# Will this change to a Trainium2 kernel pass its check?

The kernel runs 3 model parts in a row (tinyllama, hgrn, minicpm2) on the 8 cores of one Trainium2 chip. It is written with Tile and Bass and kept as a source tree under src/, which a build step joins into one file. The check builds it, runs it in the instruction-level simulator with the race detector on, and compares the outputs with a reference. The source before the change passes.

## The change

~~~diff
--- a/src/schedule.py
+++ b/src/schedule.py
@@ -14,7 +14,7 @@
 GROUPS = (
     ("mixA", "mixB", "xg1A", "xg1 sums A", "mixC", "xg1B", "xg1 sums B", "xg1C", "xg1 sums C"),
     (
-        "part1A", "y0A", "y0 sums A", "part1B", "part1C", "y0B", "y0 sums B", "zA", "y0C", "y0 sums C", "zB", "xg2A",
+        "part1A", "y0A", "part1B", "y0 sums A", "part1C", "y0B", "y0 sums B", "zA", "y0C", "y0 sums C", "zB", "xg2A",
         "xg2 sums A", "zT", "xg2T", "xg2 sums T", "xg2B", "xg2 sums B", "zD", "part2T", "x3",
     ),
     ("xg2D", "xg2 sums D", "part2B", "m", "x4", "part2D", "part2A", "y2"),
@@ -34,8 +34,7 @@
         cx.stream = Stream(cx, LOADS)
         with tc.manual_schedule(engines=ORDERED):
             start(cx)
-            tinyllama(cx)
-            minicpm2(cx, hgrn(cx))
+            minicpm2(cx, hgrn(cx, tinyllama(cx)))
             cx.exchange.finish()
 def start(cx):
     consts.warm(cx)
@@ -56,6 +55,7 @@
     some(woven, 1)
     vectors.turn(cx)
     gates.prepare(cx)
+    matmul.keep_warm(cx, 2560, 3)
     a, b, c = (project1.run(cx, chunk, n) for n, chunk in enumerate(ALL))
     cx.stream.hold(some(a, 1))
     cx.stream.feed("wgu1", count=2)
@@ -63,7 +63,10 @@
     some(b, 3)
     up, scale = mlp1.up_by_rows(cx, A, (3, 4, 5)), mlp1.row(cx, A)
     cx.stream.hold(some(up, 1))
-    cx.stream.feed("wgu1", "wd1", "wg2", "wp2")
+    cx.stream.depth = 4
+    cx.stream.feed("wgu1", "wd1")
+    cx.stream.depth = 3
+    cx.stream.feed("wg2", "wp2")
     go(b)
     some(up, 6)
     some(scale, 1)
@@ -89,10 +92,10 @@
     cx.stream.hold(last)
     some(summed, 1)
     p2.finish_gates(cx, 3)
-    go(summed)
-def hgrn(cx):
+    return summed
+def hgrn(cx, summed):
     cx.stream.feed("wgu2_rest", "wd2")
-    go(mlp1.down(cx, B, DOWN))
+    go(mlp1.down(cx, B, DOWN), summed)
     for piece in (4, 5):
         p2.finish_gates(cx, piece)
     go(mlp1.down(cx, C, DOWN))
~~~

## Review

The diff alters src/schedule.py: the GROUPS order, the tinyllama to hgrn hand-over, a keep_warm call and the stream depth. Question: what do the lines around these hunks define, which generators are woven, and where do the feeds and holds stand?

~~~text
$ cat -n src/schedule.py | sed -n '1,80p'
1	from concourse import bass, mybir
2	from src.common import arena, consts, matmul, vectors
3	from src.common.chunks import A, ALL, B, BODY, C, TAIL
4	from src.common.ctx import BF16, F32, Ctx
5	from src.common.exchange import Exchange
6	from src.common.stream import Stream
7	from src.common.weave import run as go, some
8	from src.tinyllama import plan as p1, inputs, qkv as qkv1, attention, project as project1, mlp as mlp1, finish as finish1
9	from src.hgrn import plan as p2, gates, scan, project as project2, mlp as mlp2, finish as finish2
10	from src.minicpm2 import plan as p3, cache, qkv as qkv3, scores, mix, project as project3, mlp as mlp3, finish as finish3
11	LOADS = vectors.LOADS + p1.LOADS + p2.LOADS + p3.LOADS
12	BUFFERS = consts.BUFFERS + p1.BUFFERS + p2.BUFFERS + p3.BUFFERS + [b for load in LOADS for b in load.buffers()]
13	EXCHANGES = p1.EXCHANGES | p2.EXCHANGES | p3.EXCHANGES
14	GROUPS = (
15	    ("mixA", "mixB", "xg1A", "xg1 sums A", "mixC", "xg1B", "xg1 sums B", "xg1C", "xg1 sums C"),
16	    (
17	        "part1A", "y0A", "y0 sums A", "part1B", "part1C", "y0B", "y0 sums B", "zA", "y0C", "y0 sums C", "zB", "xg2A",
18	        "xg2 sums A", "zT", "xg2T", "xg2 sums T", "xg2B", "xg2 sums B", "zD", "part2T", "x3",
19	    ),
20	    ("xg2D", "xg2 sums D", "part2B", "m", "x4", "part2D", "part2A", "y2"),
21	)
22	UP, DOWN = (6, 0, 1, 2), (3, 4, 5)
23	ORDERED = {getattr(mybir.EngineType, e) for e in ("PE", "Activation", "DVE", "Pool", "SP")}
24	def run(tc, ins, outs):
25	    places = arena.solve(BUFFERS)
26	    with tc.tile_pool(name="arena", bufs=1) as sbuf, tc.psum_pool(name="banks", bufs=1) as psum:
27	        cx = Ctx(tc, dict(ins), outs, sbuf, psum, places)
28	        owned = bass.ds((cx.pid % 6) * 256, 256)
29	        for name in ("hgrn_w_o", "minicpm2_w_o"):
30	            cx.ins[name + "_own"] = cx.ins[name][:, owned]
31	        for name in vectors.OWNED:
32	            cx.ins[name + "_own"] = cx.ins[name][owned]
33	        cx.ins["tinyllama_x_own"] = cx.ins["tinyllama_x"][:, bass.ds(cx.pid * 256, 256)]
34	        cx.stream = Stream(cx, LOADS)
35	        with tc.manual_schedule(engines=ORDERED):
36	            start(cx)
37	            tinyllama(cx)
38	            minicpm2(cx, hgrn(cx))
39	            cx.exchange.finish()
40	def start(cx):
41	    consts.warm(cx)
42	    consts.identity(cx, "ident", BF16)
43	    consts.identity(cx, "ident32", F32)
44	    inputs.load(cx)
45	    cx.stream.feed("vec_rows", "wo1")
46	    cx.stream.feed("wgu1", count=4)
47	    cx.stream.feed("x_own", "own_rows", "bias_o")
48	    cx.stream.feed("wgu1", count=3)
49	    cx.stream.depth = 3
50	    cx.exchange = Exchange(cx, [[(name, EXCHANGES[name]) for name in group] for group in GROUPS])
51	def tinyllama(cx):
52	    consts.build(cx)
53	    qkv1.prepare(cx)
54	    matmul.keep_warm(cx, 7168, 4)
55	    woven = attention.run(cx)
56	    some(woven, 1)
57	    vectors.turn(cx)
58	    gates.prepare(cx)
59	    a, b, c = (project1.run(cx, chunk, n) for n, chunk in enumerate(ALL))
60	    cx.stream.hold(some(a, 1))
61	    cx.stream.feed("wgu1", count=2)
62	    go(a, woven)
63	    some(b, 3)
64	    up, scale = mlp1.up_by_rows(cx, A, (3, 4, 5)), mlp1.row(cx, A)
65	    cx.stream.hold(some(up, 1))
66	    cx.stream.feed("wgu1", "wd1", "wg2", "wp2")
67	    go(b)
68	    some(up, 6)
69	    some(scale, 1)
70	    some(up, 3)
71	    go(scale)
72	    scale = mlp1.row(cx, B)
73	    some(up, 2)
74	    some(scale, 1)
75	    some(up, 2)
76	    go(scale, up)
77	    up, scale = mlp1.up(cx, B, UP), mlp1.row(cx, C)
78	    some(up, 1)
79	    some(c, 3)
80	    some(up, 1)
~~~

The lines show GROUPS passed to Exchange at line 50, the Stream made at 34, depth 3 set at 49. The lines after 80, holding the end of tinyllama, are not yet seen. Question: what do the remaining lines of src/schedule.py run after the hand-over, and which other holds and feeds follow?

~~~text
$ cat -n src/schedule.py | sed -n '80,150p'
80	    some(up, 1)
81	    go(c, up)
82	    cx.stream.feed("wgu2")
83	    go(mlp1.down(cx, A, DOWN))
84	    some(scale, 1)
85	    up, summed = mlp1.up(cx, C, UP, scale), finish1.reduce(cx, A, 3)
86	    for piece in range(3):
87	        last = some(up, 1)
88	        p2.finish_gates(cx, piece)
89	    cx.stream.hold(last)
90	    some(summed, 1)
91	    p2.finish_gates(cx, 3)
92	    go(summed)
93	def hgrn(cx):
94	    cx.stream.feed("wgu2_rest", "wd2")
95	    go(mlp1.down(cx, B, DOWN))
96	    for piece in (4, 5):
97	        p2.finish_gates(cx, piece)
98	    go(mlp1.down(cx, C, DOWN))
99	    gated, summed = gates.run(cx, A, (6, 0, 1, 2, 4)), finish1.reduce(cx, B, 5)
100	    some(gated, 2)
101	    some(summed, 1)
102	    some(gated, 1)
103	    go(summed, gated, scan.run(cx, A, [A]))
104	    stored = finish1.store(cx, A, (3, 5))
105	    some(stored, 2)
106	    go(finish1.reduce(cx, C, 3))
107	    gated = gates.run(cx, B, (6, 0, 1, 2, 4))
108	    cx.stream.hold(some(gated, 1))
109	    cx.stream.feed("wq3", "k_past")
110	    go(gated, scan.run(cx, B, [B]))
111	    a, sent, scale = project2.run(cx, A, A, 3), scan.run(cx, C, [TAIL, BODY]), mlp2.row(cx, A)
112	    some(a, 2)
113	    gated = gates.run(cx, C, (5, 6, 0, 1, 2))
114	    some(gated, 2)
115	    go(a, gated)
116	    some(sent, 1)
117	    qkv3.prepare(cx)
118	    go(stored, finish1.store(cx, B, (3, 5)))
119	    some(scale, 1)
120	    up = mlp2.up(cx, A, (3, 4), scale)
121	    some(up, 2)
122	    projected, turning = project2.run(cx, TAIL, C, 6), cache.turn(cx, (2, 5))
123	    cx.stream.hold(some(projected, 1))
124	    cx.stream.feed("v_past", "wp3")
125	    b, few, scale = project2.run(cx, B, B, 5), mlp2.few(cx, TAIL, (0, 1)), mlp2.row(cx, B, False)
126	    go(projected, up)
127	    some(b, 2)
128	    some(few, 1)
129	    go(b, sent)
130	    some(turning, 2)
131	    go(few)
132	    some(turning, 7)
133	    go(finish2.reduce(cx, TAIL, TAIL, 6), turning)
134	    some(scale, 1)
135	    up = mlp2.up(cx, B, (3, 4), scale)
136	    some(up, 2)
137	    go(finish1.store(cx, C, (0, 1)))
138	    return up
139	def minicpm2(cx, b):
140	    asking, scored, mixed = qkv3.run(cx), scores.run(cx), mix.run(cx)
141	    cx.stream.hold(some(asking, 1))
142	    d = project2.run(cx, BODY, C, 6)
143	    some(d, 2)
144	    go(asking)
145	    cx.stream.feed("wgu3")
146	    some(scored, 1)
147	    go(d, b, scored)
148	    cx.stream.feed("wd3")
149	    go(mlp2.down(cx, B, (4, 5, 7)), mixed)
150	    scale = mlp2.row(cx, BODY)
~~~

Lines 85 to 99 of src/schedule.py show finish1.reduce(cx, A, 3) now unfinished while mlp1.down(cx, B, DOWN) with banks (3, 4, 5) runs, so bank 3 may be shared. Question: where are reduce, down, go, some, hold, feed, keep_warm and the Exchange class with its methods defined?

~~~text
$ grep -rnE 'def (reduce|down|run|some|hold|feed|keep_warm|reduced|finish|send|receive|bank|place|psum|up_by_rows)\b|class (Exchange|Stream|Ctx)|y0 sums|"part1' src
src/minicpm2/mix.py:5:def run(cx):
src/minicpm2/mlp.py:24:def down(cx):
src/minicpm2/project.py:6:def run(cx):
src/minicpm2/finish.py:4:def run(cx):
src/minicpm2/scores.py:4:def run(cx):
src/minicpm2/qkv.py:24:def run(cx):
src/schedule.py:17:        "part1A", "y0A", "y0 sums A", "part1B", "part1C", "y0B", "y0 sums B", "zA", "y0C", "y0 sums C", "zB", "xg2A",
src/schedule.py:24:def run(tc, ins, outs):
src/common/ctx.py:5:class Ctx:
src/common/ctx.py:25:    def bank(self, shape, dtype, ring):
src/common/stream.py:15:class Stream:
src/common/stream.py:21:    def feed(self, *names, count=None):
src/common/stream.py:26:    def hold(self, instruction):
src/common/weave.py:1:def run(*stages):
src/common/weave.py:5:def some(stage, units):
src/common/matmul.py:9:def keep_warm(cx, columns, bank):
src/common/exchange.py:10:class Exchange:
src/common/exchange.py:43:    def finish(self):
src/common/exchange.py:45:    def hold(self, instruction):
src/common/exchange.py:50:    def send(self, name, parts, form="repeat"):
src/tinyllama/mlp.py:21:def up_by_rows(cx, chunk, ring):
src/tinyllama/mlp.py:49:def down(cx, chunk, ring):
src/tinyllama/mlp.py:52:        cx.exchange.free_sources("part1A")
src/tinyllama/mlp.py:53:    part = cx.tile("part1", [128, 8, 2, n], BF16)
src/tinyllama/mlp.py:60:    cx.exchange.send("part1" + chunk.name, [(recv[:], part[:].rearrange("p s m t -> p s (m t)"), "R p S f -> S p R f")], form="rearrange")
src/tinyllama/project.py:4:def run(cx, chunk, bank):
src/tinyllama/plan.py:14:    ("part1", 4096, "downA", "gatesB", 2), ("recv1A", 4096, "upA", "upC"), ("recv1B", 4096, "upA", "gatesA"), ("recv1C", 4096, "upA", "gatesA"),
src/tinyllama/plan.py:61:        "part1": [("recv1", c.name, every, BF16)],
src/tinyllama/plan.py:63:        "y0 sums ": [("sums_all", "y0" + c.name, [8, c.n], F32)],
src/tinyllama/finish.py:4:def reduce(cx, chunk, bank):
src/tinyllama/attention.py:9:def run(cx):
src/tinyllama/attention.py:118:    def send(self, copy):
src/build.py:181:    def place(name):
src/hgrn/gates.py:8:def run(cx, chunk, banks):
src/hgrn/mlp.py:22:def down(cx, part, ring):
src/hgrn/project.py:5:def run(cx, chunk, whole, bank):
src/hgrn/finish.py:4:def reduce(cx, part, whole, bank):
src/hgrn/scan.py:3:def run(cx, chunk, parts):
~~~

The grep pointed to src/common/exchange.py lines 10, 43, 45 and 50 and showed a free_sources call for part1A at line 52 of src/tinyllama/mlp.py. Question: does send check the order of names against GROUPS, and how do the semaphores and waits count each exchange?

~~~text
$ cat -n src/common/exchange.py | sed -n '1,80p'
1	from concourse import mybir
2	from concourse.replica_groups import get_cc_xor_peer_info
3	from src.common.ctx import F32
4	GROUPS = [list(range(8))]
5	ARMS = 256
6	FROM_ALL = "recv3"
7	SLOTS = 64
8	LOOSE = 6
9	ROWS = "R p f -> S p R f"
10	class Exchange:
11	    def __init__(self, cx, groups):
12	        self.cx, self.groups, self.at, self.todo, self.unread = cx, groups, -1, [], {}
13	        self._open_next()
14	    def _open_next(self):
15	        self.at += 1
16	        if self.at == len(self.groups):
17	            return
18	        cx, group = self.cx, self.groups[self.at]
19	        self.todo = [name for name, _ in group]
20	        self._settle()
21	        landing = [self._landing(*tile) for _, tiles in group for tile in tiles]
22	        slots = SLOTS if self.at == 0 else 2 * len(group)
23	        self.opening = cx.tc.collective(replica_groups=GROUPS, shared_outs=landing, sems=slots, stream=f"group{self.at % 2}")
24	        self.cc = self.opening.__enter__()
25	        self.free = list(self.cc.sems)
26	    def _landing(self, buffer, chunk, shape, dtype):
27	        tile = self.cx.tile(buffer, shape, dtype, chunk)
28	        if buffer == FROM_ALL:
29	            self.cx.nc.gpsimd.memset(tile[:], 0.0)
30	        return tile[:]
31	    def _sent(self, name):
32	        assert self.todo.pop(0) == name, name
33	        if not self.todo:
34	            self.opening.__exit__(None, None, None)
35	            self._open_next()
36	    def _settle(self, loose=LOOSE):
37	        self.free_sources(*list(self.unread)[: max(len(self.unread) - loose, 0)])
38	    def free_sources(self, *names):
39	        for name in names:
40	            if name in self.unread:
41	                cc, slot, count, sources = self.unread.pop(name)
42	                cc.wait_inc(slot, count, acquire_for_writing=sources, block_collective=True)
43	    def finish(self):
44	        self._settle(0)
45	    def hold(self, instruction):
46	        cx = self.cx
47	        gate = cx.nc.gpsimd.memset(cx.tile("tiny", [1, 1], F32)[:], 0.0)
48	        how = mybir.DependencyInfo(mybir.DependencyClass.Sync, mybir.DependencyReason.DATA)
49	        cx.tc.add_manual_dep(gate.ins, instruction.ins.name, how, reason="one exchange after the other")
50	    def send(self, name, parts, form="repeat"):
51	        assert self.todo[0] == name, (self.todo, name)
52	        self._settle()
53	        cc, arrived, read = self.cc, self.free.pop(), self.free.pop()
54	        total = 0
55	        for dst, src, pattern in parts:
56	            total += cc.remote_dma_broadcast_einops(dst, src, remote_sem=arrived, local_sem=read, **{form: pattern})
57	        cc.wait_inc(arrived, total, acquire=[dst for dst, _, _ in parts])
58	        count = len(parts) * self.cx.nc.gpsimd.remote_dma_broadcast_local_sem_inc
59	        self.unread[name] = (cc, read, count, [src for _, src, _ in parts])
60	        self._sent(name)
61	    def send_192(self, name, full, half, sent_full, sent_half):
62	        self.send(name, [(full, sent_full, ROWS), (half[0:64, 1:9], sent_half, ROWS), (half[64:128, 0:8], sent_half, ROWS)])
63	    def send_words(self, name, dst, src):
64	        self.send(name, [(dst[:].bitcast(F32), src[:].bitcast(F32), ROWS)])
65	    def send_to_rank0(self, name, parts):
66	        assert self.todo[0] == name, (self.todo, name)
67	        cx, cc, arrived = self.cx, self.cc, [self.free.pop() for _ in parts]
68	        for arm in cx.tc.SwitchCoreId([mybir.EngineType.Pool], n=ARMS):
69	            rank = arm.logical % 8
70	            peer = _route(arm, rank, 0)
71	            for (_, slot, src, senders), slots in zip(parts, arrived):
72	                if rank < senders:
73	                    cc.remote_dma(slot(rank), src, remote_sem=slots, pid=peer.peer_pid, routing_id=peer.peer_routing_id, dma_engine_mask=peer.peer_dma_mask)
74	            if rank == 0:
75	                for (dst, _, _, senders), slots in zip(parts, arrived):
76	                    engines = sum(bin(_route(arm, r, 0).peer_dma_mask).count("1") for r in range(senders))
77	                    cc.wait_inc(slots, engines, acquire=[dst])
78	        self._sent(name)
79	def _route(arm, sender, receiver):
80	    return get_cc_xor_peer_info(arm.logical - arm.logical % 8 + sender, sender ^ receiver, node_id_4=arm.node_id_4)
~~~

The grep also placed reduce at line 4 of src/tinyllama/finish.py, the stage that line 99 and the moved go(summed) concern. Question: where does reduce yield, which exchange does it send after each yield, and how does it use its bank argument?

~~~text
$ cat -n src/tinyllama/finish.py | sed -n '1,45p'
1	from concourse import mybir
2	from src.common import residual, transpose
3	from src.common.ctx import ACT, BF16
4	def reduce(cx, chunk, bank):
5	    nc, n = cx.nc, chunk.n
6	    y = cx.tile("y0", [128, 2, n], BF16, chunk.name)
7	    residual.reduce_received(cx, cx["recv1" + chunk.name], cx["xn1" + chunk.name][:], y[:], (bank,))
8	    residual.gather(cx, chunk, y, "y0")
9	    sq = cx.tile("sq", [128, 2, n], BF16, "y0" + chunk.name)
10	    nc.scalar.activation(out=sq[:], in_=y[:], func=ACT.Square)
11	    yield
12	    residual.send_sums(cx, chunk, "y0")
13	    yield
14	def store(cx, chunk, ring):
15	    nc, every = cx.nc, cx["y0_all" + chunk.name]
16	    rows = cx.tile("y0_rows", [128, 2, 8, 128], BF16)
17	    for half, copy in enumerate((nc.vector.tensor_copy, nc.scalar.copy)):
18	        ps = cx.bank([128, 8, 128], BF16, ring)
19	        for i in range(8):
20	            transpose.to_bank(cx, ps[:, i, :], [(0, every[:, 4 * half + i // 2, (i % 2) * 128 : (i % 2) * 128 + 128])])
21	        copy(rows[:, half], ps[:])
22	        yield
23	    for arm in cx.tc.SwitchCoreId([mybir.EngineType.SP], n=128):
24	        if arm.logical % 8 == 0:
25	            nc.sync.dma_start(out=cx.outs[0][chunk.lo : chunk.lo + 128], in_=rows[:].rearrange("p h i c -> p (h i c)"))
26	    yield
~~~

The grep placed down at line 49 of src/tinyllama/mlp.py with its free_sources call at 52 and its send at 60. Question: where does down yield, and when does free_sources wait relative to the send of part1A?

~~~text
$ cat -n src/tinyllama/mlp.py | sed -n '1,62p'
1	from src.common import glu, matmul, norm, pipeline
2	from src.common.chunks import C
3	from src.common.ctx import ALU, BF16, F32
4	from src.tinyllama.config import D, KT
5	from src.tinyllama.plan import join_end
6	W = "wgu1"
7	def _tiles(i):
8	    return [(0, 640)] if i == 5 else [(0, i * 128), (1, 768 + i * 128)]
9	def row(cx, chunk):
10	    return norm.gathered_row(cx, cx["sums_allxg1" + chunk.name][:], D, "row2", (7,), chunk.name)
11	def _hidden(cx, chunk):
12	    hid = cx.tile("hid1", [128, 6, chunk.n], BF16, chunk.name)
13	    cx.nc.gpsimd.memset(hid[64:128, 5, :], 0.0)
14	    return hid
15	def _gated(cx, i, ps, row, hid):
16	    if i == 4:
17	        glu.gated(cx, ps[:, 0:1], row[:], hid[:, 4:5, :])
18	        glu.gated_split(cx, ps[:, 1, 0], row[:], hid[0:64, 5, :])
19	    else:
20	        glu.gated(cx, ps[:], row[:], hid[:, i : i + 2, :])
21	def up_by_rows(cx, chunk, ring):
22	    x, n = cx["xg1_all" + chunk.name], chunk.n
23	    hid = _hidden(cx, chunk)
24	    banks = [cx.bank([128, 2, 2, n], F32, (bank,)) for bank in ring]
25	    for k in range(KT):
26	        rhs = x[:, k // 2, (k % 2) * n : (k % 2) * n + n]
27	        join_end(cx, k)
28	        for i in range(6):
29	            tiles = _tiles(i)
30	            for side, at in tiles:
31	                start, stop = k == 0 and i % 2 == side == 0, k == KT - 1 and i % 2 == 1 and side == tiles[-1][0]
32	                last = cx.nc.tensor.matmul(banks[i // 2][:, i % 2, side], lhsT=cx.stream.ktile(W, k)[:, at : at + 128], rhs=rhs, start=start, stop=stop)
33	        yield last
34	    for i, ps in zip((0, 2, 4), banks):
35	        _gated(cx, i, ps, cx["row2" + chunk.name], hid)
36	def up(cx, chunk, ring, scale=()):
37	    x, n = cx["xg1_all" + chunk.name], chunk.n
38	    hid = _hidden(cx, chunk)
39	    ktiles = [(k, x[:, k // 2, (k % 2) * n : (k % 2) * n + n]) for k in range(KT)]
40	    for i in (0, 2, 4):
41	        ps = cx.bank([128, 2, 2, n], F32, ring)
42	        for j in range(2):
43	            for side, at in _tiles(i + j):
44	                last = matmul.accumulate(cx, [(ps[:, j, side], lambda k, at=at: cx.stream.ktile(W, k)[:, at : at + 128])], ktiles)
45	        for _ in scale:
46	            pass
47	        _gated(cx, i, ps, cx["row2" + chunk.name], hid)
48	        yield last
49	def down(cx, chunk, ring):
50	    hid, n = cx["hid1" + chunk.name], chunk.n
51	    if chunk is C:
52	        cx.exchange.free_sources("part1A")
53	    part = cx.tile("part1", [128, 8, 2, n], BF16)
54	    def weights(s, m, k):
55	        at = s * 256 + m * 128
56	        return cx.stream.ktile("wd1", k)[:, at : at + 128]
57	    used = [hid, *cx.stream.arrived["wd1"]]
58	    pipeline.sums(cx, "down1", [128, 2, n], ring, 8, [(k, hid[:, k, :]) for k in range(6)], weights, used, (part, lambda s: part[:, s]))
59	    recv = cx["recv1" + chunk.name]
60	    cx.exchange.send("part1" + chunk.name, [(recv[:], part[:].rearrange("p s m t -> p s (m t)"), "R p S f -> S p R f")], form="rearrange")
61	    yield
~~~

Line 51 of exchange.py asserts the order; finish.py 11-13 leaves one unit in summed, mlp.py 60-61 sends part1B before its yield. Hazards: bank 3 and sums tile under down, bank 3 under keep_warm, unread slot counts, and depth 4 on an ordered queue. Question: what does depth govern in stream.py, found from line 34 of schedule.py?

~~~text
$ cat -n src/common/stream.py | sed -n '1,75p'
1	from concourse import mybir
2	from src.common.ctx import BF16
3	RING = 6
4	class Load:
5	    def __init__(self, name, first, last, pieces, aside=False):
6	        self.name, self.first, self.last, self.pieces, self.aside = name, first, last, pieces, aside
7	    def buffers(self):
8	        out = []
9	        for i, (shape, *_) in enumerate(self.pieces):
10	            size = 2
11	            for n in shape[1:]:
12	                size *= n
13	            out.append((f"{self.name}.{i}", size, self.first, self.last))
14	        return out
15	class Stream:
16	    def __init__(self, cx, loads):
17	        self.cx, self.turn, self.gate, self.depth = cx, 0, None, RING
18	        self.loads = {load.name: load for load in loads}
19	        self.arrived = {load.name: [] for load in loads}
20	        self.ring = [cx.tc.alloc_semaphore(f"weights{i}") for i in range(RING)]
21	    def feed(self, *names, count=None):
22	        for name in names:
23	            todo = self.loads[name].pieces[len(self.arrived[name]) :]
24	            for shape, fill, *prepare in todo[:count]:
25	                self._start(name, shape, fill, *prepare)
26	    def hold(self, instruction):
27	        self.gate = instruction
28	    def _start(self, name, shape, fill, prepare=None):
29	        cx, aside = self.cx, self.loads[name].aside
30	        if aside:
31	            semaphore, queue = cx.tc.alloc_semaphore(f"aside {name}{len(self.arrived[name])}"), cx.nc.scalar
32	        else:
33	            semaphore, queue = self.ring[self.turn % self.depth], cx.nc.sync
34	            self.turn += 1
35	        tile = cx.tile(f"{name}.{len(self.arrived[name])}", shape, BF16)
36	        parts = fill(cx.ins, tile)
37	        if prepare is not None:
38	            prepare(cx.nc, tile)
39	        with cx.tc.tile_critical(name="load", done={(semaphore, 16 * len(parts)): [tile]}):
40	            section = cx.tc.active_crit_inst
41	            for dst, src in parts:
42	                queue.dma_start(out=dst, in_=src).then_inc(semaphore, 16)
43	        if self.gate is not None and not aside:
44	            how = mybir.DependencyInfo(mybir.DependencyClass.Sync, mybir.DependencyReason.DATA)
45	            cx.tc.add_manual_dep(section, self.gate.ins.name, how, reason="weights held for an exchange")
46	            self.gate = None
47	        self.arrived[name].append(tile)
48	    def ktile(self, name, k, *more):
49	        for tile in [tile for load in (name, *more) for tile in self.arrived[load]]:
50	            if k < tile.shape[1]:
51	                return tile[:, k, :]
52	            k -= tile.shape[1]
53	        raise IndexError((name, k))
54	def by_columns(w, width=512):
55	    return [(at, w[:, at : at + width]) for at in range(0, w.shape[1], width)]
56	def by_ktiles(count, columns, chunk, parts):
57	    def piece(k, n):
58	        def fill(ins, t):
59	            out = []
60	            for at, src in parts(ins):
61	                src = src.rearrange("(kt p) n -> p kt n", p=128)[:, k : k + n]
62	                out.append((t[:, :, at : at + src.shape[2]], src))
63	            return out
64	        return [128, n, columns], fill
65	    return [piece(k, min(chunk, count - k)) for k in range(0, count, chunk)]
~~~

Depth sets the modulus that picks one of six semaphores (stream.py 33), and a tile_critical with a done mapping wraps each load on nc.sync (39-42), so a changed modulus decides which loads share a count. Question: which code in lib/concourse defines tile_critical and handles done, and what does it do for a reused semaphore?

~~~text
$ grep -rnE 'def tile_critical|\bdone\b.*(sem|tile|crit)|crit.*\bdone\b|done_sem|outstanding.*sem|reus.*semaphore|semaphore.*reus' lib/concourse
(library or docs, not printed)
~~~

The grep pointed to lib/concourse/tile_rust.pyi, where tile_critical is declared at line 849; it did not show the rule for a reused semaphore. Question: do the stub and its comment there say whether a second section counting on the same semaphore waits for the first, or is refused?

~~~text
$ cat -n lib/concourse/tile_rust.pyi | sed -n '845,915p'
(library or docs, not printed)
~~~

Lines 849 to 855 of that stub gave only a signature, so the rule for a semaphore named by two sections was not shown. The depth hazard from stream.py 33 and 39 stays open. Question: do the pages in docs state what a second tile_critical with a done entry on the same semaphore waits for?

~~~text
$ grep -rnE 'done=|`done`|tile_critical.*semaphore|semaphore.*tile_critical' docs
(library or docs, not printed)
~~~

Docs 02-tile.md line 147 says values in done count from a section's entry and that sections may share a semaphore, which supports a changed modulus. Now the sources: y0 sums A moves after part1B, so exchange.py 36-42 frees it later. Question: which phases in tinyllama/plan.py, lines 10-66, bound part1, sq, y0 and the sums tiles?

~~~text
$ cat -n src/tinyllama/plan.py | sed -n '6,68p'
6	    ("junk", 4096, "in", "attn"), ("h1", 12288, "in", "attn"),
7	    ("gain32", 64, "in", "attn"), ("wide", 1536, "in", "attn"), ("table", 1536, "in", "attn"), ("wkv", 4096, "in", "attn"),
8	    ("raw", 768, "in", "attn", 2), ("both", 1536, "in", "attn", 2), ("turned", 2304, "in", "attn"), ("v", 1152, "in", "attn"),
9	    ("p", 1536, "in", "attn", 4), ("pT", 1536, "in", "attn", 4),
10	    ("mixT", 512, "in", "downB", 3), ("mix_allA", 4096, "in", "proj"), ("mix_allB", 4096, "in", "proj"), ("mix_allC", 4096, "in", "upB"),
11	    ("xn1", 1024, "proj", "gatesA", 3), ("xg1", 512, "proj", "gatesA", 3),
12	    ("xg1_allA", 4096, "in", "upA"), ("xg1_allB", 4096, "in", "upB"), ("xg1_allC", 4096, "in", "upC"),
13	    ("row2", 512, "upA", "upC", 3), ("hid1A", 1536, "upA", "downA"), ("hid1B", 1536, "upB", "downB"), ("hid1C", 1536, "upC", "downB"),
14	    ("part1", 4096, "downA", "gatesB", 2), ("recv1A", 4096, "upA", "upC"), ("recv1B", 4096, "upA", "gatesA"), ("recv1C", 4096, "upA", "gatesA"),
15	    ("y0", 512, "upC", "qkv3", 3), ("y0_rows", 4096, "gatesA", "qkv3", 2),
16	    ("y0_allA", 4096, "upA", "gatesA"), ("y0_allB", 4096, "upA", "proj2"), ("y0_allC", 4096, "upA", "qkv3"),
17	]
18	def _p_major(name, chunk):
19	    def piece(k):
20	        def fill(ins, t):
21	            return [(t[:], ins[name].rearrange("(p kt) n -> p kt n", kt=KT)[:, k : k + chunk])]
22	        return fill
23	    return piece
24	def _kv_piece(ins, t):
25	    return [(t[:, i], ins["tinyllama_w_" + x].rearrange("(p kt) n -> p kt n", kt=KT)) for i, x in enumerate("kv")]
26	def _down_last(ins, t):
27	    return [(t[0:64, 0, at : at + 512], part) for at, part in by_columns(ins["tinyllama_w_down"][640:704])]
28	def _pad(nc, t):
29	    nc.vector.memset(t[64:128, 0], 0.0)
30	_down = by_ktiles(5, 2048, 1, lambda ins: by_columns(ins["tinyllama_w_down"][0:640]))
31	def _x_piece(tile):
32	    def fill(ins, t):
33	        return [(t[:], ins["tinyllama_x"][tile * 128 : tile * 128 + 128])]
34	    return fill
35	def _gain(ins, t):
36	    return [(t[:], ins["tinyllama_g_a"].rearrange("(p kt) -> p kt", kt=KT))]
37	def _angles(ins, t):
38	    return [(t[:, i], ins["tinyllama_" + x].rearrange("(t p) e -> p t e", p=128)) for i, x in enumerate(("cos", "sin"))]
39	def _own(ins, t):
40	    return [(t[:], ins["tinyllama_x_own"].rearrange("(t p) d -> p t d", p=128))]
41	LOADS = [
42	    Load("gain1", "in", "attn", [([128, KT], _gain)]),
43	    Load("angles", "in", "attn", [([128, 2, TT, 32], _angles)]),
44	    Load("x_own", "in", "upB", [([128, TT, 256], _own)]),
45	    Load("x1", "in", "attn", [([128, 2048], _x_piece(tile)) for tile in range(TT)]),
46	    Load("raw_kv", "in", "attn", [([128, 2, KT, 64], _kv_piece)]),
47	    Load("wq", "in", "attn", [([128, 4, 256], _p_major("tinyllama_w_q", 4)(k)) for k in range(0, KT, 4)]),
48	    Load("wo1", "in", "upB", by_ktiles(KT, 256, 4, lambda ins: [(0, ins["tinyllama_w_o"])])),
49	    Load("wgu1", "in", "upC", by_ktiles(KT, 2 * HIDDEN + 64, 1, lambda ins: [(0, ins["tinyllama_w_gate"]), (HIDDEN + 64, ins["tinyllama_w_up"])])),
50	    Load("wd1", "proj", "downB", _down + [([128, 1, 2048], _down_last, _pad)]),
51	]
52	def join_end(cx, k):
53	    t = cx.stream.arrived["wgu1"][k]
54	    cx.nc.scalar.copy(t[:, :, HIDDEN : HIDDEN + 64], t[:, :, 2 * HIDDEN :])
55	def _third(c):
56	    every = [128, 8, 2 * c.n]
57	    return {
58	        "mix": [("mix_all", c.name, every, BF16)],
59	        "xg1": [("xg1_all", c.name, every, BF16)],
60	        "xg1 sums ": [("sums_all", "xg1" + c.name, [8, c.n], F32)],
61	        "part1": [("recv1", c.name, every, BF16)],
62	        "y0": [("y0_all", c.name, every, BF16)],
63	        "y0 sums ": [("sums_all", "y0" + c.name, [8, c.n], F32)],
64	    }
65	EXCHANGES = {name + c.name: tiles for c in ALL for name, tiles in _third(c).items()}
~~~

Plan lines 13-16 let part1 live to gatesB, y0 to qkv3 and recv1A to upC; sq and the sums source have no line there. Open: their place during down B, and the bank for send_sums and keep_warm. Question: where are sq and sums buffers bounded, and which literal banks does the code take?

~~~text
$ grep -rnE '\("sq|"(own_|my_|part_|local_)?sums?(_all|_own|_mine|_sent)?[A-Za-z0-9]*"|def send_sums|cx\.exchange\.send.*sums|cx\.bank\(.*\([0-9]|def keep_warm|keep_warm\(|def bank|self\.psum|^    ring = |_ring|RING' src
src/minicpm2/mix.py:7:    ps = cx.bank([128, BLOCKS, ROWS], BF16, (0,))
src/minicpm2/mix.py:12:    new = cx.bank([SEQS, ROWS], BF16, (1,))
src/minicpm2/mix.py:31:    ps = cx.bank([64, 6, 128], BF16, (0,))
src/minicpm2/mlp.py:7:    out = cx.live["down3"] = cx.bank([128, 384], F32, (0,))
src/minicpm2/mlp.py:10:    gate, lift = (cx.bank([SEQS, HIDDEN], F32, (n,)) for n in (4, 5))
src/minicpm2/mlp.py:19:    ps = cx.bank([120, 4, SEQS], BF16, (6,))
src/minicpm2/project.py:8:    banks = [cx.bank([128, SEQS], F32, (1 + m,)) for m in range(2)]
src/minicpm2/project.py:14:    sq = cx.tile("sq3", [128, 2, SEQS], BF16)
src/minicpm2/plan.py:13:    ("xn3", 192, "proj3", "proj3"), ("sq3", 96, "proj3", "proj3"), ("x4", 100, "proj2", "fin3"), ("x4_all", 832, "qkv3", "fin3"),
src/minicpm2/finish.py:10:    ps = cx.bank([128, 384], F32, (1,))
src/minicpm2/scores.py:6:    mixed = cx.live["mixed3"] = cx.bank([128, 6, 64], F32, (6,))
src/minicpm2/scores.py:8:    ps = cx.bank([ROWS, 1024], F32, (2,))
src/minicpm2/qkv.py:27:    ps = cx.bank([SEQS, 320], F32, (0,))
src/minicpm2/qkv.py:49:    ps = cx.bank([64, 4, SEQS], BF16, (1,))
src/schedule.py:54:    matmul.keep_warm(cx, 7168, 4)
src/common/ctx.py:8:        self.sbuf, self.psum, self.places = sbuf, psum, places
src/common/ctx.py:25:    def bank(self, shape, dtype, ring):
src/common/ctx.py:28:        return self.psum.tile(list(shape), dtype, offset=ring[turn % len(ring)] * BANK, name=f"bank{ring[turn % len(ring)]}")
src/common/stream.py:3:RING = 6
src/common/stream.py:17:        self.cx, self.turn, self.gate, self.depth = cx, 0, None, RING
src/common/stream.py:20:        self.ring = [cx.tc.alloc_semaphore(f"weights{i}") for i in range(RING)]
src/common/consts.py:16:    ("sums", 512, "proj", "proj3", 4),
src/common/consts.py:17:    ("sums_all", 512, FIRST, "proj3", 10),
src/common/consts.py:21:    ("sq", 512, "proj", "qkv3", 3),
src/common/vectors.py:28:    nc, ps = cx.nc, cx.bank([128, COUNT], BF16, (7,))
src/common/matmul.py:9:def keep_warm(cx, columns, bank):
src/common/residual.py:19:def send_sums(cx, chunk, name):
src/common/residual.py:21:    ps = cx.bank([1, n], F32, (7,))
src/common/residual.py:24:    sums = cx.tile("sums", [1, n], F32)
src/common/residual.py:26:    cx.exchange.send(f"{name} sums {chunk.name}", [(cx["sums_all" + name + chunk.name][:], sums[:], "R p f -> S (R p) f")])
src/tinyllama/inputs.py:10:    nc, ps = cx.nc, cx.bank([128, 2 * TT, 128], BF16, (5,))
src/tinyllama/inputs.py:32:        ps = cx.bank([128, 4, 128], BF16, (0, 1, 2, 3))
src/tinyllama/mlp.py:10:    return norm.gathered_row(cx, cx["sums_allxg1" + chunk.name][:], D, "row2", (7,), chunk.name)
src/tinyllama/project.py:22:    sq, xn = cx.tile("sq", [128, 2, n], BF16, name + chunk.name), cx.tile(to, [128, 2, n], F32, chunk.name)
src/tinyllama/plan.py:60:        "xg1 sums ": [("sums_all", "xg1" + c.name, [8, c.n], F32)],
src/tinyllama/plan.py:63:        "y0 sums ": [("sums_all", "y0" + c.name, [8, c.n], F32)],
src/tinyllama/finish.py:9:    sq = cx.tile("sq", [128, 2, n], BF16, "y0" + chunk.name)
src/tinyllama/attention.py:88:        self.banks = [cx.bank([128, 2, 512], F32, (2 * pair,)) for pair in range(PAIRS)]
src/tinyllama/attention.py:105:        ps = cx.bank([128, 2, t + 1, 128], BF16, (4 + pair,))
src/tinyllama/qkv.py:11:    ps = cx.live[f"qkv{t}"] = cx.bank([128, 3, 128], F32, (4 + t,))
(44 lines in all)
~~~

The grep bounded the buffers: sums has four slots from proj to proj3, sq three from proj to qkv3, and send_sums takes bank 7, not 3. Whether attention still holds bank 3 at keep_warm was not shown (attention.py 88 takes two-bank tiles from 2*pair), and weave.py was not read. Question: does the check pass with the changed order, depth and keep_warm?

## Verdict

1. The change sends y0 sums A after part1B, adds keep_warm on bank 3, and uses modulus 4 for the wgu1 pieces still left at that feed and for the wd1 loads.
2. Order: finish.py 7-11 lies in the unit run at schedule.py 90; send_sums remains. down sends part1B (mlp.py 60) before its yield, so the new GROUPS order likely fits exchange.py 51. The run function in weave.py was not read.
3. Memory under down B: recv1A ends in upC (plan.py 14), and its reader is in the earlier unit. The remaining unit uses bank 7 (residual.py 21) and sums, live to proj3 (consts.py 16); sq lives to qkv3 (consts.py 21). Bank 3 of down is not in the way.
4. Sources: exchange.py 36-42 keeps six unread sends. y0 sums A moves from index 2 to 3 and is freed by index 10, zB; its slot of four returns at xg2 sums T, later. part1B is freed sooner. part1A is still freed at mlp.py 52.
5. Depth: stream.py 33 shares semaphores at any modulus; the docs count values from section entry. An unchanged 6 to 3 switch already exists. The entry wait itself was not read, so a semaphore race is unlikely but open.
6. keep_warm on bank 3 weighs most: attention.py 88 may reach it. project1.run gets bank 0 while attention is unfinished, so its banks are likely done by then. This stays open, weighed as likely harmless.

Forecast: passes.

## The check

~~~text
tile_stack_tinyllama_hgrn_minicpm2.py: 42 modules, 1590 lines
Relative error of output 0 in the simulator: 5.338e-03
Relative error of output 1 in the simulator: 7.072e-03
Relative error of output 2 in the simulator: 7.201e-03
1 passed
~~~

## What the pass rests on

The check passed, so no hazard fired, including the three left open: the bank 3 tile of keep_warm, the shared load semaphores and the weave order. The weightiest guard candidate is free_sources of part1A at src/tinyllama/mlp.py 52. Question: where does lib/concourse/tile.py define wait_inc and its acquire_for_writing argument?

~~~text
$ grep -rnE 'def wait_inc|acquire_for_writing|block_collective|def local_sem|local_sem=' lib/concourse/tile.py
(library or docs, not printed)
~~~

The grep placed wait_inc at lines 727 to 806 of lib/concourse/tile.py, with acquire_for_writing at 733 and 789 and block_collective at 734. Question: which later accesses does acquire_for_writing hold back?

~~~text
$ cat -n lib/concourse/tile.py | sed -n '727,806p'
(library or docs, not printed)
~~~

The grep also pointed to lines 607 to 679 of lib/concourse/tile.py, where local_sem slots and their waits are described beside acquire_for_writing. Question: does that text say whether a write to a send's source is refused, held or left unordered when no wait on its local_sem slot comes first?

~~~text
$ cat -n lib/concourse/tile.py | sed -n '603,682p'
(library or docs, not printed)
~~~

Earlier output showed tiles made by cx.tile in src/common/ctx.py, where class Ctx begins at line 5 and bank at line 25. Question: how does tile choose the slot of a buffer such as part1 with two slots, and is part1C a new Tile tile over part1A's memory?

~~~text
$ cat -n src/common/ctx.py | sed -n '1,45p'
1	from concourse import mybir
2	BF16, F32, I32 = mybir.dt.bfloat16, mybir.dt.float32, mybir.dt.int32
3	ALU, ACT = mybir.AluOpType, mybir.ActivationFunctionType
4	BANK = 2048
5	class Ctx:
6	    def __init__(self, tc, ins, outs, sbuf, psum, places):
7	        self.tc, self.nc, self.ins, self.outs = tc, tc.nc, ins, outs
8	        self.sbuf, self.psum, self.places = sbuf, psum, places
9	        self.live, self.turns = {}, {}
10	        self.pid = self.nc.sync.partition_id()
11	    def tile(self, name, shape, dtype, chunk=""):
12	        place = name + chunk if name + chunk in self.places else name
13	        offset, step, slots = self.places[place]
14	        turn = self.turns.get(place, 0)
15	        self.turns[place] = turn + 1
16	        size = 2 if dtype == BF16 else 4
17	        for n in shape[1:]:
18	            size *= n
19	        assert size <= step, f"{name}: {size} bytes in a buffer of {step}"
20	        t = self.sbuf.tile(list(shape), dtype, offset=offset + (turn % slots) * step, name=f"{name}{turn}")
21	        self.live[name + chunk] = t
22	        return t
23	    def __getitem__(self, name):
24	        return self.live[name]
25	    def bank(self, shape, dtype, ring):
26	        turn = self.turns.get(ring, 0)
27	        self.turns[ring] = turn + 1
28	        return self.psum.tile(list(shape), dtype, offset=ring[turn % len(ring)] * BANK, name=f"bank{ring[turn % len(ring)]}")
~~~

The last lines showed that ctx.py 13-20 rotates a buffer's tiles over its slots, and plan.py 14 gives part1 two. part1C therefore reuses part1A's slot. Question: does the kernel still build when the early wait at src/tinyllama/mlp.py 52 is gone?

free_sources("part1A") at src/tinyllama/mlp.py 52 executes the wait on part1A's local slot before part1C is placed in the same slot. Without it, the changed order keeps part1A among the six unread sends past part1C, and its wait, naming part1A as source, comes in a later _settle (exchange.py 36-42). Tile likely counts that wait as part1A's last use, while part1C's accesses stand ahead of it on Pool's fixed order, so the build should stop on a tile slot.

~~~diff
--- a/src/tinyllama/mlp.py
+++ b/src/tinyllama/mlp.py
@@ -49,7 +49,7 @@
 def down(cx, chunk, ring):
     hid, n = cx["hid1" + chunk.name], chunk.n
     if chunk is C:
-        cx.exchange.free_sources("part1A")
+        pass
     part = cx.tile("part1", [128, 8, 2, n], BF16)
     def weights(s, m, k):
         at = s * 256 + m * 128
~~~

Likely a deadlock at the build: Tile's scheduler should report part1C waiting for the slot of part1A, whose release stands behind the later wait in Pool's order; the 8 cores should never run.

~~~text
tile_stack_tinyllama_hgrn_minicpm2.py: 42 modules, 1590 lines
E   concourse.bass_interp.DeadlockException: Deadlock detected!
E   Tile part12_2197 (needed by I-5575, InstRemoteWaitInc from src/common/pipeline.py:10) is waiting for a slot of tag 'offset=0 bytes=4096 bufs=1 align_bytes=32' of pool 'arena' (bufs=1); all of that tag's slots are held by part10_1627.
E   If the tiles on a line above must be live at the same time, raise bufs= for their tag or give some of them another tag.
E   If tiles on the same bytes must be live at the same time, give one of them other bytes, for example with offset= or a larger ring window.
Core 0 deadlocked waiting for tile slot part12_2197 (space=SB, bytes=524288, tag=Some("offset=0 bytes=4096 bufs=1 align_bytes=32_arena_95")) in I-5575
(cores stuck: [0]; every core's waits and its program are in check.log)
1 failed
~~~

## Why

In src/schedule.py the new GROUPS puts "y0 sums A" after "part1B", as go(mlp1.down(cx, B, DOWN), summed) now does; the assert at src/common/exchange.py 51 compares each name passed to send with that list, and the changed kernel passed. part1 has two slots (src/tinyllama/plan.py 14), so its third tile takes the first one's place, and free_sources("part1A") at src/tinyllama/mlp.py 52 traces part1A's wait before that tile. With this call removed, Tile's scheduler stopped at the build: part12 waited for a slot held by part10. That guard is untouched by the change; no run isolates the new order, stream depth 4 or keep_warm on bank 3. In these runs the kernel passed with part1A's wait traced before the tile reusing its slot, and failed to build without that early wait.

Read before the verdict: src/schedule.py:1-80, src/schedule.py:80-150, src/common/exchange.py:1-80, src/tinyllama/finish.py:1-45, src/tinyllama/mlp.py:1-62, src/common/stream.py:1-75, lib/concourse/tile_rust.pyi:845-915, src/tinyllama/plan.py:6-68.
